# Will this change to a Trainium2 kernel pass its check?

The kernel runs 3 model parts in a row (siglip, confl, internlm) on the 8 cores of one Trainium2 chip. It is written with Tile and Bass and kept as a source tree under src/, which a build step joins into one file. The check builds it, runs it in the instruction-level simulator with the race detector on, and compares the outputs with a reference. The source before the change passes.

## The change

~~~diff
--- a/src/common/exchange.py
+++ b/src/common/exchange.py
@@ -10,4 +10,7 @@
     nc.gpsimd.remote_sem_update_broadcast(s.hello, s.sent, release=[])
 def sent(nc, s):
     nc.gpsimd.wait_ge(s.sent, 16 * s.sends)
+def window(nc, s):
+    sent(nc, s)
+    nc.gpsimd.nop().then_inc(s.window, 1)
 
--- a/src/common/sems.py
+++ b/src/common/sems.py
@@ -3,7 +3,7 @@
 vec_in1 vec_in2 vec_in3 qk_pe qk_dve qk_act v_pe
 v_act v_dve res_pe h1_act h1_dve vec_in cst_dve vec_pe vec_dve rot_pe rot_dve
 rot_act tab_pe tab_dve norm_in glu_pe glu_act glu_dve cv_pe cv_dve cv_tr
-cv_act nb_pe nb_dve ns_dve sent sent0 il_rms il_new il_pt norm_in2 y2_pe y2_act kt_pe kt_act il_pe il_dve il_act il_sq fold_dve il_fold
+cv_act window nb_pe nb_dve ns_dve sent sent0 il_rms il_new il_pt norm_in2 y2_pe y2_act kt_pe kt_act il_pe il_dve il_act il_sq fold_dve il_fold
 fold_pe fold_w fold_k hand_pe y_dve""".split()
 HALVES = ["own_pe", "own_dve", "own_act", "res_in"]
 REMOTE = ["gat0", "gat1", "sct00", "sct01", "sct10", "sct11", "conv", "yout0", "yout1", "yout2", "last", "free", "hello", "rms"]
--- a/src/prologue.py
+++ b/src/prologue.py
@@ -38,43 +38,42 @@
     wait = lambda sem, n: nc.sync.wait_ge(sem, ARRIVE * n)
     keys = lambda *r: iplan.keys(nc.sync, a, stream, ins, range(*r))
     values = lambda *r: iplan.values(nc.sync, a, stream, ins, range(*r))
-    wait(s.gat[1], 1)
+    early = lambda n: nc.sync.wait_ge(s.window, n)
+    early(1)
     splan.load_rest(nc, a, s, stream, ins)
     cplan.load_first(nc, a, stream, ins)
     cplan.load(nc, a, stream, ins, cplan.WO)
     cplan.load(nc, a, stream, ins, cplan.PW2)
     nc.sync.wait_ge(s.vec_pe, 4)
-    wait(s.sct[1][1], 1)
     keys(0, 1)
-    wait(s.gat[1], 2)
+    early(2)
     keys(1, 2)
+    values(1, 2)
     wait(s.sct[0][1], 2)
     keys(2, 3)
     cplan.load(nc, a, stream, ins, cplan.WQ)
     wait(s.sct[1][1], 2)
-    keys(3, 5)
-    wait(s.sct[0][1], 3)
-    keys(5, 7)
+    keys(3, 4)
+    early(3)
+    keys(4, 6)
+    values(2, 3)
     wait(s.gat[1], 4)
     cplan.load_gated(nc, a, s, ins, pid)
     iplan.weights(nc.sync, a, stream, ins)
-    values(0, 2)
+    values(0, 1)
+    keys(6, 8)
     cplan.load_norm(nc, a, s, ins)
-    wait(s.sct[1][1], 4)
-    keys(7, 8)
     wait(s.gat[1], 5)
     cplan.load_last(nc.sync, a, stream, ins, cplan.F2UP)
-    values(2, 3)
     wait(s.conv, 1)
     cplan.load_last(nc.sync, a, stream, ins, cplan.F2DOWN)
     wait(s.sct[1][1], 5)
-    iplan.last(nc.sync, a, stream, ins)
-    wait(s.gat[0], 6)
     values(3, 4)
     wait(s.sct[1][1], 6)
     values(4, 5)
     wait(s.gat[1], 7)
     values(5, 8)
+    iplan.last(nc.sync, a, stream, ins)
 def columns(nc, a, s, vs, vt, vc):
     ps = a.f32(7, vs.w)
     nc.tensor.wait_ge(s.col_act, 1)
--- a/src/schedule.py
+++ b/src/schedule.py
@@ -37,6 +37,7 @@
     warm(nc, a, 3, 2)
     schain.settle(nc, a, s, 1)
     own.launch(nc, a, s, 1, 0, 288)
+    exchange.window(nc, s)
     own.save(nc, a, s, 1, 0, 288)
     fold1()
     warm(nc, a, 7, 2)
@@ -55,6 +56,7 @@
     down1 = lambda h, hooks: ff.down(nc, a, s, stream, h, "f1", 10 + 4 * h, (24 + 4 * h, 20 + 4 * h, 4), cplan.F1DOWN, hooks)
     up1(0, {2: lambda: take(1), 3: lambda: go(1, 1)})
     down1(0, {0: lambda: out(1, 1)})
+    exchange.window(nc, s)
     nc.tensor.wait_ge(s.tab_dve, 3)
     key(0)
     cqkv.fold(nc, a, s, stream, C("b_q")[:, 0:3])
--- a/src/siglip/attn.py
+++ b/src/siglip/attn.py
@@ -8,6 +8,7 @@
     mix = lambda hd, h: a["mixT"][0:DH, hd, h * 256 : h * 256 + 256]
     for sem in (s.qk_dve, s.qk_act):
         nc.tensor.wait_ge(sem, 2)
+    nc.gpsimd.wait_ge(s.zero, 2)
     def fill():
         qkv.keys(nc, a, s, 1, (0, 1))
         qkv.keep_q(nc, a, s, 1)
--- a/src/siglip/plan.py
+++ b/src/siglip/plan.py
@@ -21,9 +21,9 @@
 def load_rest(nc, a, s, stream, ins):
     g = lambda n: ins[f"siglip_{n}"]
     put = lambda i, out, in_: stream.load(nc.sync, i, out, in_)
-    nc.sync.wait_ge(s.zero, 1)
+    put(UP, a["sw_up"][:, :, :], rows(g("w_up"), 9))
+    nc.sync.wait_ge(s.zero, 2)
     put(WO, a["sw_o"][0:DH, :, :], g("w_o").rearrange("(h p) n -> p h n", p=DH))
-    put(UP, a["sw_up"][:, :, :], rows(g("w_up"), 9))
     put(DOWN, a["sw_down"][:, 0:4, :], rows(g("w_down")[0:512, :], 4))
     put(DOWN_T, a["sw_down"][0:26, 4, :], g("w_down")[512:538, :])
 
--- a/src/siglip/qkv.py
+++ b/src/siglip/qkv.py
@@ -8,9 +8,9 @@
 BANKS = (4, 7, 5, 6)
 V = (2, 4)
 def clear(nc, a, s):
-    for n in ("sw_o", "qT", "kT", "mixT"):
+    for n in ("qT", "kT", "mixT", "sw_o"):
         x = nc.gpsimd.memset(a[n][64:128, :, :], 0.0)
-        n in ("sw_o", "mixT") and x.then_inc(s.zero, 1)
+        n in ("mixT", "sw_o") and x.then_inc(s.zero, 1)
 FOLD = 3
 def fold(nc, a, s, stream, part):
     t, w, ps, bias = nc.tensor, a["sw_qkv"], a.f32(FOLD, 6), a["biasA"]
@@ -50,7 +50,7 @@
             x = t.matmul(ps, w[:, i, c, hd * DH : hd * DH + DH], tokens.half(hall, c), start=c == 0, stop=c == K - 1, skip_group_check=True)
         x.then_inc(s.qk_pe, 1)
 def keep_q(nc, a, s, h):
-    nc.vector.wait_ge(s.zero, 2)
+    nc.vector.wait_ge(s.zero, 1)
     nc.vector.wait_ge(s.fold_dve, 1)
     cols = slice(h * 256, h * 256 + 256)
     for hd in range(HEADS):
@@ -58,7 +58,7 @@
         ps, b = a.f32(BANKS[hd])[0:DH, cols], a["qkvb"][0:DH, hd : hd + 1]
         nc.vector.tensor_scalar(a["qT"][0:DH, hd, cols], ps, b, SCALE, ALU.add, ALU.mult).then_inc(s.qk_dve, 1)
 def keep_k(nc, a, s):
-    nc.scalar.wait_ge(s.zero, 2)
+    nc.scalar.wait_ge(s.zero, 1)
     nc.scalar.wait_ge(s.fold_dve, 1)
     for hd in range(HEADS):
         nc.scalar.wait_ge(s.qk_pe, 5 + hd)
--- a/src/siglip/start.py
+++ b/src/siglip/start.py
@@ -1,4 +1,4 @@
-from src.common import own
+from src.common import exchange, own
 from src.siglip import entry, qkv
 from src.siglip.config import W
 def run(nc, a, s, stream, cols, columns, finish, small):
@@ -10,6 +10,7 @@
     for h in range(2):
         entry.settle(nc, a, s, h)
         own.launch(nc, a, s, h, -1, W, h == 0)
+    exchange.window(nc, s)
     qkv.clear(nc, a, s)
     qkv.scale_k(nc, a, s, stream)
     for part in range(3):
~~~

## Review

The change replaces waits on peer arrivals in src/prologue.py with waits on a new semaphore named window. Which waits and loads stand in the changed function of src/prologue.py, and which semaphores do they use?

~~~text
$ cat -n src/prologue.py | sed -n '1,80p'
1	from src.common import consts, exchange, gains, vectors
2	from src.common.exchange import ARRIVE
3	from src.confl import plan as cplan
4	from src.internlm import plan as iplan
5	from src.siglip import entry, qkv
6	from src.siglip import plan as splan
7	def first(nc, a, s, stream, ins, vs, vc, vt):
8	    pid = nc.scalar.partition_id()
9	    entry.load(nc, a, s, ins, pid)
10	    splan.vectors(vs, ins)
11	    vectors.load(nc.sync, vs, a["rowS"], s.vec_in, slice(splan.FIRST))
12	    splan.load(nc, a, stream, ins)
13	    consts.make(nc, a, s)
14	    exchange.prepare(nc, s)
15	    cplan.vectors(vc, vt, ins)
16	    iplan.vectors(vc, vt, ins)
17	    cplan.vectors_pid(vc, ins, pid)
18	    vectors.load(nc.sync, vs, a["rowS"], s.vec_in1, slice(splan.FIRST, None))
19	    vectors.load(nc.sync, vt, a["rowT"], s.vec_in3)
20	    vectors.load(nc.sync, vc, a["rowC"], s.vec_in2, slice(-cplan.PIDS))
21	    vectors.load(nc.scalar, vc, a["rowC"], s.vec_in2, slice(-cplan.PIDS, None))
22	    here = nc.sync.partition_id()
23	    nc.tensor.wait_ge(s.con_dve, 1)
24	    return here
25	def first_columns(nc, a, s, vs):
26	    ps = a.f32(7, vs.w)
27	    vectors.columns(nc, a, vs, a["rowS"], ps, (s.vec_in, 16 * splan.FIRST), s.vec_pe, slice(0, 18))
28	    nc.scalar.wait_ge(s.vec_pe, 1)
29	    nc.scalar.copy(a["biasA"][:, :], ps[:, 0:9])
30	    nc.scalar.copy(a["gainA"][:, :], ps[:, 9:18]).then_inc(s.col_act, 1)
31	def small(nc, a, s, stream, ins):
32	    for eng in (nc.scalar, nc.gpsimd):
33	        eng.wait_ge(s.gat[1], ARRIVE)
34	    gains.load(nc.gpsimd, a, s, ins)
35	    splan.load_rows(nc, a, stream, ins)
36	    cplan.load_rows(nc, a, stream, ins)
37	def bulk(nc, a, s, stream, ins, pid):
38	    wait = lambda sem, n: nc.sync.wait_ge(sem, ARRIVE * n)
39	    keys = lambda *r: iplan.keys(nc.sync, a, stream, ins, range(*r))
40	    values = lambda *r: iplan.values(nc.sync, a, stream, ins, range(*r))
41	    wait(s.gat[1], 1)
42	    splan.load_rest(nc, a, s, stream, ins)
43	    cplan.load_first(nc, a, stream, ins)
44	    cplan.load(nc, a, stream, ins, cplan.WO)
45	    cplan.load(nc, a, stream, ins, cplan.PW2)
46	    nc.sync.wait_ge(s.vec_pe, 4)
47	    wait(s.sct[1][1], 1)
48	    keys(0, 1)
49	    wait(s.gat[1], 2)
50	    keys(1, 2)
51	    wait(s.sct[0][1], 2)
52	    keys(2, 3)
53	    cplan.load(nc, a, stream, ins, cplan.WQ)
54	    wait(s.sct[1][1], 2)
55	    keys(3, 5)
56	    wait(s.sct[0][1], 3)
57	    keys(5, 7)
58	    wait(s.gat[1], 4)
59	    cplan.load_gated(nc, a, s, ins, pid)
60	    iplan.weights(nc.sync, a, stream, ins)
61	    values(0, 2)
62	    cplan.load_norm(nc, a, s, ins)
63	    wait(s.sct[1][1], 4)
64	    keys(7, 8)
65	    wait(s.gat[1], 5)
66	    cplan.load_last(nc.sync, a, stream, ins, cplan.F2UP)
67	    values(2, 3)
68	    wait(s.conv, 1)
69	    cplan.load_last(nc.sync, a, stream, ins, cplan.F2DOWN)
70	    wait(s.sct[1][1], 5)
71	    iplan.last(nc.sync, a, stream, ins)
72	    wait(s.gat[0], 6)
73	    values(3, 4)
74	    wait(s.sct[1][1], 6)
75	    values(4, 5)
76	    wait(s.gat[1], 7)
77	    values(5, 8)
78	def columns(nc, a, s, vs, vt, vc):
79	    ps = a.f32(7, vs.w)
80	    nc.tensor.wait_ge(s.col_act, 1)
~~~

The function bulk, lines 37 to 77, issues its loads on the sync queue behind waits; keys, values, last and weights come from src/internlm/plan.py. Which tiles do those loads write, and do they carry waits of their own before overwriting memory?

~~~text
$ cat -n src/internlm/plan.py | sed -n '1,80p'
1	KEY = range(40, 48)
2	VAL = range(50, 58)
3	W = range(60, 66)
4	WO = 66
5	KB, KQ, VB = 16, 8, 32
6	def vectors(vec, row, ins):
7	    for t in range(2):
8	        vec.add(f"ilm_g{t}", ins["internlm_g_a"][1024 * t : 1024 * t + 1024], 8)
9	    for n in ("cos", "sin"):
10	        row.add(n, ins[f"internlm_{n}"][0, :], starts=(0, 64))
11	def keys(eng, a, stream, ins, chunks):
12	    src = ins["internlm_k_past"].rearrange("(c b) k (q r) e -> c (b k q) (r e)", b=KB, q=KQ)
13	    for c in chunks:
14	        stream.load(eng, KEY[c], a["kTc"][:, KB * c : KB * c + KB, :].rearrange("p b e -> p (b e)"), src[c, :, :])
15	def values(eng, a, stream, ins, chunks):
16	    for c in chunks:
17	        src = ins["internlm_v_past"][KB * c : KB * c + KB].rearrange("(n z) k (p x) e -> z p (n k) (x e)", z=2, x=2)
18	        part, lo = divmod(KB * c, VB)
19	        for z in range(2):
20	            out = a[f"v{part}"][64 * z : 64 * z + 64, lo // 2 : lo // 2 + KB // 2, :, :].rearrange("p n x e -> p n (x e)")
21	            stream.load(eng, VAL[c] + 100 * (1 - z), out, src[z])
22	def weights(eng, a, stream, ins):
23	    for i, n in enumerate("qkv"):
24	        for t in range(2):
25	            src = ins[f"internlm_w_{n}"][1024 * t : 1024 * t + 1024, :].rearrange("(p c) n -> p c n", c=8)
26	            stream.load(eng, W[2 * i + t], a[f"iw_{n}"][:, 8 * t : 8 * t + 8, :], src)
27	def last(eng, a, stream, ins):
28	    stream.load(eng, WO, a["iw_o"][:, :, :], ins["internlm_w_o"].rearrange("(k p) n -> p k n", p=128))
~~~

The loads in src/internlm/plan.py write kTc, v0 onward by part, iw_q, iw_k, iw_v and iw_o through stream.load, and lines 11 to 28 show no wait. Where in src are the tiles kTc, v and iw_o placed in memory and read?

~~~text
$ grep -rnE 'kTc|"v[0-9]|f"v\{|iw_|class Stream|def load\(|sw_up|sw_o"|class .*:$' src
src/internlm/mix.py:36:                x = t.matmul(out[:, b % n : b % n + 2, :], a[f"v{part}"][:, c // 2, i, :], weights[:, b // 2, i, :, :], start=False, stop=last, skip_group_check=True)
src/internlm/mix.py:52:        x = t.matmul(ps, a["hall0"][:, r, g * 128 : g * 128 + 128], a["iw_o"][:, k, :], start=False, stop=k == 15, skip_group_check=True)
src/internlm/plan.py:14:        stream.load(eng, KEY[c], a["kTc"][:, KB * c : KB * c + KB, :].rearrange("p b e -> p (b e)"), src[c, :, :])
src/internlm/plan.py:20:            out = a[f"v{part}"][64 * z : 64 * z + 64, lo // 2 : lo // 2 + KB // 2, :, :].rearrange("p n x e -> p n (x e)")
src/internlm/plan.py:26:            stream.load(eng, W[2 * i + t], a[f"iw_{n}"][:, 8 * t : 8 * t + 8, :], src)
src/internlm/plan.py:28:    stream.load(eng, WO, a["iw_o"][:, :, :], ins["internlm_w_o"].rearrange("(k p) n -> p k n", p=128))
src/internlm/scores.py:21:        x = t.matmul(out[:, b, :], a["kTc"][:, b, :], a["qI"][:, b, :], start=b == 0, stop=b == B - 1, skip_group_check=True)
src/internlm/qkv.py:14:    for part in (a["iw_q"], a["iw_k"], a["iw_v"]):
src/internlm/qkv.py:28:        part, first = ((a["iw_q"], 0), (a["iw_q"], B), (a["iw_k"], 0), (a["iw_v"], 0))[m]
src/internlm/keys.py:5:    t, out = nc.tensor, a["kTc"][:, plan.KB * c : plan.KB * c + plan.KB, :]
src/common/arena.py:6:class Arena:
src/common/gains.py:6:def load(eng, a, s, ins):
src/common/stream.py:2:class Stream:
src/common/stream.py:8:    def load(self, eng, key, out, in_):
src/common/plan.py:47:    yield chain(94880, 128480, ("sw_qkv", BF, 128, 3, 9, 144), ("sw_o", BF, 128, 2, 1152), ("sw_up", BF, 128, 9, 538), ("sw_down", BF, 128, 5, 1152))
src/common/plan.py:48:    yield chain(94464, 102656, ("v0", BF, 128, 16, 2, 128))
src/common/plan.py:49:    yield chain(102656, 110848, ("v1", BF, 128, 16, 2, 128))
src/common/plan.py:50:    yield chain(112096, 128480, ("v2", BF, 128, 16, 2, 128), ("v3", BF, 128, 16, 2, 128))
src/common/plan.py:53:    yield chain(128480, 144864, ("iw_q", BF, 128, 16, 256), ("iw_k", BF, 128, 16, 128), ("iw_v", BF, 128, 16, 128))
src/common/plan.py:54:    yield chain(144864, 153056, ("iw_o", BF, 128, 16, 256))
src/common/plan.py:55:    yield chain(175584, SLAB, ("kTc", BF, 128, 128, 128))
src/common/vectors.py:1:class Vectors:
src/common/vectors.py:14:def load(eng, vec, row, sem, part=slice(None)):
src/common/sems.py:10:class Sems:
src/confl/plan.py:22:def load(nc, a, stream, ins, which):
src/build.py:43:class Module:
src/build.py:158:def load(name):
src/siglip/ff.py:11:    gains.bias(nc, a, s, gains.M, a.f32(7, 5), columns(a["sw_up"]), [(m, FF[m]) for m in parts], done)
src/siglip/attn.py:29:    gains.scale(nc, a, s, gains.M, lambda c: a["sg_up"][:, c, :], lambda c: a["sw_up"][:, c, :])
src/siglip/attn.py:35:    return mlp.steps(nc, a, s, h, (6 * h, 4 * h, 2 * h), D, lhs, [128, 128], a["sw_o"], ready, stream.at(plan.WO), (1, 4), banks=(2, 3, 0, 1))
src/siglip/plan.py:14:def load(nc, a, stream, ins):
src/siglip/plan.py:25:    put(WO, a["sw_o"][0:DH, :, :], g("w_o").rearrange("(h p) n -> p h n", p=DH))
src/siglip/plan.py:26:    put(UP, a["sw_up"][:, :, :], rows(g("w_up"), 9))
src/siglip/qkv.py:11:    for n in ("sw_o", "qT", "kT", "mixT"):
src/siglip/qkv.py:13:        n in ("sw_o", "mixT") and x.then_inc(s.zero, 1)
src/siglip/entry.py:4:def load(nc, a, s, ins, pid):
~~~

The grep showed src/common/plan.py lines 47 to 55 placing sw_up, v0 to v3, iw_o and kTc by byte range. Which other tiles in src/common/plan.py share those ranges?

~~~text
$ cat -n src/common/plan.py | sed -n '1,80p'
1	from concourse import mybir
2	BF, F = mybir.dt.bfloat16, mybir.dt.float32
3	SLAB = 208896
4	def chain(o, end, *items):
5	    out = {}
6	    for name, dtype, *shape in items:
7	        n = 4 if dtype == F else 2
8	        for s in shape[1:]:
9	            n *= s
10	        out[name] = (o, shape, dtype)
11	        o += -(-n // 32) * 32
12	    assert o <= end, (items[0][0], o, end)
13	    return out
14	def constants():
15	    yield chain(0, 2176, ("ident", BF, 128, 128), ("sel", BF, 128, 2, 32), ("gsum", F, 128, 128), ("selg", BF, 4, 128),
16	                ("perm", BF, 128, 128), ("fold", F, 128, 32), ("ident32", F, 128, 128), ("junk", F, 128, 8), ("ones", F, 128, 1), ("parity", F, 128, 2))
17	    yield chain(208352, 208896, ("ones1", F, 1, 128), ("eps", F, 1, 2, 2))
18	    yield chain(2176, 11072, ("biasA", BF, 128, 9), ("gainA", F, 128, 9), ("vecS", F, 128, 64),
19	                ("vecC", F, 128, 64), ("taps", F, 128, 17), ("brow", BF, 4, 8, 288), ("qkvb", F, 128, 6))
20	def owner():
21	    both = lambda name, dtype, n: ((name + "0", dtype, 128, n), (name + "1", dtype, 128, n))
22	    yield chain(11072, 22528, ("xown", F, 128, 2, 288), *both("xn", BF, 288), *both("tmp", F, 288),
23	                *both("hsend", BF, 288), ("st", F, 128, 2, 6), ("mv", F, 128, 2, 2), ("tot", F, 128, 2, 4), ("nw", F, 128, 2, 8),
24	                *both("y0_", BF, 288), *both("y1_", BF, 256), ("y2", BF, 128, 256),
25	                ("selh", BF, 128, 2, 32), ("selgh", BF, 4, 128))
26	def exchange():
27	    both = lambda name, *shape: ((name + "0", BF, *shape), (name + "1", BF, *shape))
28	    yield chain(22528, 55296, *both("hall", 128, 8, 288), *both("part", 128, 2, 1152), *both("recv", 128, 2, 1152), *both("hid", 128, 5, 256))
29	    yield chain(50176, 55296, ("y2all", BF, 128, 8, 256))
30	    yield chain(31744, 40960, ("h1", BF, 128, 9, 512))
31	    yield chain(50176, 55296, ("x64", BF, 64, 1152))
32	def scratch():
33	    yield chain(55296, 67776, ("qT", BF, 128, 2, 512), ("kT", BF, 128, 2, 512), ("V", BF, 128, 4, 144), ("P", BF, 128, 3, 512),
34	                ("PT", BF, 128, 2, 512), ("mixT", BF, 128, 2, 512), ("sm", F, 128, 4, 4))
35	    yield chain(55296, 67776, ("rowS", BF, 1, 5632))
36	    yield chain(67776, 86272, ("cs", BF, 128, 2, 4, 32), ("cexp", BF, 128, 8, 128), ("cosT", BF, 128, 512), ("sinT", BF, 128, 512),
37	                ("swap", BF, 128, 128), ("diag", BF, 128, 15, 128), ("uT", BF, 128, 526), ("qraw", BF, 128, 512), ("kraw", BF, 128, 512),
38	                ("vraw", BF, 128, 2, 256), ("rt", F, 128, 2, 256), ("sig", F, 128, 2, 256), ("cst", F, 128, 4, 6), ("cmv", F, 128, 4, 2),
39	                ("csq", F, 128, 2, 4), ("ctot", F, 128, 2, 4), ("cstall", F, 128, 8, 8), ("cn", BF, 128, 4, 128))
40	    yield chain(68288, 70336, ("inverse", BF, 128, 3, 128))
41	    yield chain(67776, 86272, ("it1", F, 128, 256), ("it2", F, 128, 128), ("rot", F, 128, 128), ("prod", F, 128, 256), ("vT", BF, 128, 128),
42	                ("vN", BF, 128, 128), ("qI", BF, 128, 128, 2), ("sT", F, 128, 256), ("im", F, 128, 6), ("isum", F, 128, 10),
43	                ("iP", F, 128, 2, 129), ("iPz", BF, 128, 2, 2, 2, 64), ("idiag", BF, 128, 2, 128), ("iPT", BF, 128, 2, 64, 2, 2), ("mixI", BF, 128, 2, 128), ("y2o", BF, 128, 256),
44	                ("rms1", F, 128, 1), ("rms", F, 128, 1), ("rscale", F, 128, 1))
45	def weights():
46	    yield chain(86272, 94464, ("normL", BF, 128, 2, 256), ("gcol", BF, 128, 41), ("bcol", BF, 128, 41), ("gain", F, 128, 41))
47	    yield chain(94880, 128480, ("sw_qkv", BF, 128, 3, 9, 144), ("sw_o", BF, 128, 2, 1152), ("sw_up", BF, 128, 9, 538), ("sw_down", BF, 128, 5, 1152))
48	    yield chain(94464, 102656, ("v0", BF, 128, 16, 2, 128))
49	    yield chain(102656, 110848, ("v1", BF, 128, 16, 2, 128))
50	    yield chain(112096, 128480, ("v2", BF, 128, 16, 2, 128), ("v3", BF, 128, 16, 2, 128))
51	    yield chain(128480, 175584, ("cw_f1up", BF, 128, 8, 512), ("cw_f1down", BF, 128, 4, 1024), ("cw_qkv", BF, 128, 3, 8, 128), ("cw_o", BF, 128, 1, 1024),
52	                ("cw_pw1", BF, 128, 2, 8, 128), ("cw_pw2", BF, 128, 1, 1024), ("cw_f2up", BF, 128, 8, 512), ("cw_f2down", BF, 128, 4, 1024))
53	    yield chain(128480, 144864, ("iw_q", BF, 128, 16, 256), ("iw_k", BF, 128, 16, 128), ("iw_v", BF, 128, 16, 128))
54	    yield chain(144864, 153056, ("iw_o", BF, 128, 16, 256))
55	    yield chain(175584, SLAB, ("kTc", BF, 128, 128, 128))
56	    yield chain(191968, 208352, ("rowT", BF, 1, 2048), ("sg_qkv", BF, 128, 3, 9, 144))
57	    yield chain(191968, 201664, ("sg_up", BF, 128, 9, 538))
58	    yield chain(175584, 191968, ("rowC", BF, 1, 4096))
59	def tables():
60	    for part in (constants, owner, exchange, scratch, weights):
61	        yield from part()
~~~

The layout gives v0 from 94464 over sw_qkv, v1 over sw_o and sw_up, kTc over rowC, rowT, sg_qkv and sg_up. Hazards: early key and value loads over these tiles, the s.zero order, window counts, a blocked gpsimd. The diff edits src/schedule.py at two places, calling exchange.window after own.launch and after down1(0). In what order do the phases run there before each call?

~~~text
$ cat -n src/schedule.py | sed -n '1,80p'
1	from concourse import mybir
2	from src import prologue
3	from src.common import exchange, gains, mlp, outputs, own, plan, vectors
4	from src.common.arena import Arena
5	from src.common.exchange import ARRIVE
6	from src.common.sems import Sems
7	from src.common.stream import Stream
8	from src.common.warm import table, warm
9	from src.confl import attn, chain, conv, ff, tables
10	from src.confl import plan as cplan
11	from src.confl import qkv as cqkv
12	from src.internlm import keys, mix, scores, spread
13	from src.internlm import qkv as iqkv
14	from src.siglip import attn as sattn
15	from src.siglip import chain as schain
16	from src.siglip import ff as sff
17	from src.siglip import start
18	ACT = mybir.ActivationFunctionType
19	BF = mybir.dt.bfloat16
20	def blocks(nc, a, s, stream, vs, vc, full):
21	    S, C = (lambda n: a["vecS"][:, vs.col[n] :]), (lambda n: a["vecC"][:, vc.col[n] :])
22	    C1 = lambda n: C(n)[:, 0:1]
23	    key = lambda c: keys.chunk(nc, a, s, stream, c, (4, 7))
24	    got = lambda h, k, factor, seeded=False: chain.collect(nc, a, s, h, k, factor, seeded)
25	    take = lambda h: chain.handover(nc, a, s, h, 1, 288)
26	    go = lambda h, k: chain.settle(nc, a, s, h, k)
27	    out = lambda h, k: own.launch(nc, a, s, h, k, 256)
28	    keep = lambda h, k: own.save(nc, a, s, h, k, 256)
29	    sattn.run(nc, a, s, stream)
30	    table(nc, a, ACT.Gelu_apprx_tanh, 0)
31	    schain.settle(nc, a, s, 0)
32	    gains.add(nc, s, gains.M, (S("b_up")[:, 0:4], a.f32(7, 4)), (S("b_up")[0:26, 4:5], a.f32(7, 5)[0:26, 4:5]))
33	    own.launch(nc, a, s, 0, 0, 288)
34	    own.save(nc, a, s, 0, 0, 288)
35	    schain.collect(nc, a, s, 1)
36	    fold1 = ff.fold(nc, a, s, stream, "f1", gains.F1, 4, cplan.F1UP, C("b_f1up")[:, 0:4])
37	    warm(nc, a, 3, 2)
38	    schain.settle(nc, a, s, 1)
39	    own.launch(nc, a, s, 1, 0, 288)
40	    own.save(nc, a, s, 1, 0, 288)
41	    fold1()
42	    warm(nc, a, 7, 2)
43	    up_bias = S("b_up")[:, 0:5]
44	    sff.up(nc, a, s, stream, 0, up_bias, {})
45	    tables.loaded(nc, s, stream)
46	    tables.expand(nc, a, s, stream, a["taps"])
47	    cqkv.clear(nc, a, s)
48	    sff.down(nc, a, s, stream, 0, {})
49	    sff.up(nc, a, s, stream, 1, up_bias, {3: lambda: take(0), 4: lambda: go(0, 1)})
50	    sff.down(nc, a, s, stream, 1, {1: lambda: out(0, 1)})
51	    table(nc, a, ACT.Silu, 1)
52	    tables.turn(nc, a, s)
53	    warm(nc, a, 3, 4)
54	    up1 = lambda h, hooks: ff.up(nc, a, s, stream, h, "f1", 10 + 4 * h, 3, C("b_f1up"), cplan.F1UP, hooks)
55	    down1 = lambda h, hooks: ff.down(nc, a, s, stream, h, "f1", 10 + 4 * h, (24 + 4 * h, 20 + 4 * h, 4), cplan.F1DOWN, hooks)
56	    up1(0, {2: lambda: take(1), 3: lambda: go(1, 1)})
57	    down1(0, {0: lambda: out(1, 1)})
58	    nc.tensor.wait_ge(s.tab_dve, 3)
59	    key(0)
60	    cqkv.fold(nc, a, s, stream, C("b_q")[:, 0:3])
61	    nc.tensor.wait_ge(s.up_act, 14)
62	    warm(nc, a, 5, 0)
63	    up1(1, {2: lambda: got(0, 2, 0.5), 3: lambda: go(0, 2)})
64	    down1(1, {})
65	    nc.gpsimd.wait_ge(s.sct[1][1], ARRIVE * 3)
66	    out(0, 2)
67	    own.seed(nc, a, s, 1, 2, 256)
68	    key(1)
69	    got(1, 2, 0.5, True)
70	    go(1, 2)
71	    nc.tensor.wait_ge(s.kt_act, 4)
72	    warm(nc, a, 10, 0)
73	    cqkv.project(nc, a, s, stream, 0, 4, C1)
74	    out(1, 2)
75	    cqkv.rotate(nc, a, s, 0)
76	    warm(nc, a, 4, 5)
77	    cqkv.project(nc, a, s, stream, 1, 4, C1)
78	    table(nc, a, ACT.Exp, 2)
79	    cqkv.rotate(nc, a, s, 1)
80	    keep(1, 2)
~~~

schedule.py lines 33, 39, 50 and 57 call own.launch ahead of the windows that the change adds there after lines 39 and 57. Which engines and semaphores does src/common/own.py use?

~~~text
$ cat -n src/common/own.py | sed -n '1,70p'
1	from concourse import mybir
2	from src.common import exchange
3	from src.common.exchange import ARRIVE
4	from src.common.rsqrt import rsqrt1
5	ALU = mybir.AluOpType
6	BANK = 5
7	BIAS = (0, 1, 4, 5, 6, 7)
8	DIRECT = ((0, 3, 4), (0, 2, 3, 4, 5))
9	HALVED = (2, 5)
10	def place(a, h, k, W):
11	    if k < 0:
12	        return a.f32(h, W)
13	    return a.f32(BANK + h, W) if k in DIRECT[h] else a["xown"][:, h, 0:W]
14	def ones(a, h, k):
15	    return (a["selh"], a["selgh"]) if k in DIRECT[h] and k in HALVED else (a["sel"], a["selg"])
16	def stat(a, h):
17	    return a.bank[BANK + h][:, 500:502]
18	def epsilon(nc, a, h, k, first):
19	    return nc.tensor.matmul(stat(a, h), a["ones1"][:, :], a["eps"][:, int(k > 0), :], start=first, stop=False, skip_group_check=True)
20	def seed(nc, a, s, h, k, W):
21	    t, ps, direct = nc.tensor, a.f32(BANK + h, W), k in DIRECT[h]
22	    t.wait_ge(s.own_dve[h], 2 * k + 2)
23	    t.wait_ge(s.own_act[h], sum(j < k for j in DIRECT[h]))
24	    if direct:
25	        t.matmul(ps, a["ident32"][:, :], a["xown"][:, h, 0:W], start=True, stop=False, skip_group_check=True)
26	    epsilon(nc, a, h, k, not direct)
27	    t.matmul(ps, ones(a, h, k)[1][:, :], a["brow"][:, BIAS[k], 0:W], start=False, stop=False, skip_group_check=True)
28	def total(nc, a, s, h, k, W):
29	    t, ps, recv, sel = nc.tensor, a.f32(BANK + h, W), a[f"recv{h}"], ones(a, h, k)[0]
30	    for u in range(2):
31	        t.wait_ge(s.sct[h][u], ARRIVE * (k + 1))
32	        for g in range(4):
33	            i = t.matmul(ps[32 * g : 32 * g + 32, :], sel[:, u, :], recv[:, u, g * W : g * W + W], start=False, stop=u == 1, skip_group_check=True)
34	    i.then_inc(s.own_pe[h], 1)
35	def add(nc, a, s, h, k, W, factor):
36	    v, x = nc.vector, a["xown"][:, h, 0:W]
37	    v.drain()
38	    v.wait_ge(s.own_pe[h], 2 * k + 2)
39	    if k not in DIRECT[h]:
40	        v.scalar_tensor_tensor(x, a.f32(BANK + h, W), factor, x, ALU.mult, ALU.add)
41	        v.drain()
42	def update(nc, a, s, h, k, W, factor=1.0):
43	    add(nc, a, s, h, k, W, factor)
44	    rows(nc, a, s, h, place(a, h, k, W))
45	def rows(nc, a, s, h, x):
46	    v, st, mv = nc.vector, a["st"][:, h, :], a["mv"][:, h, :]
47	    v.bn_stats(st, x)
48	    v.drain()
49	    v.bn_aggr(mv, st)
50	    v.drain()
51	    v.scalar_tensor_tensor(mv[:, 1:2], mv[:, 0:1], mv[:, 0:1], mv[:, 1:2], ALU.mult, ALU.add).then_inc(s.own_dve[h], 1)
52	def average(nc, a, s, h, k):
53	    nc.tensor.wait_ge(s.own_dve[h], 2 * k + 3)
54	    nc.tensor.matmul(stat(a, h), a["gsum"][:, :], a["mv"][:, h, :], start=False, stop=True, skip_group_check=True).then_inc(s.own_pe[h], 1)
55	def moments(nc, a, s, h, k):
56	    v, ps, tot = nc.vector, stat(a, h), a["tot"][:, h, :]
57	    v.wait_ge(s.own_pe[h], 2 * k + 3)
58	    v.tensor_scalar(tot[:, 2:3], ps[:, 0:1], ps[:, 0:1], ps[:, 1:2], ALU.mult, ALU.subtract)
59	    return ps[:, 0:1], rsqrt1(v, tot[:, 2:3], a["nw"][:, h, :])
60	def normalize(nc, a, s, h, k, W):
61	    mean, r = moments(nc, a, s, h, k)
62	    nc.vector.drain()
63	    nc.vector.tensor_scalar(a[f"xn{h}"][:, 0:W], place(a, h, k, W), mean, r, ALU.subtract, ALU.mult)
64	    turn(nc, a, s, h, W)
65	def turn(nc, a, s, h, W):
66	    v, xn, K = nc.vector, a[f"xn{h}"][:, 0:W], W // 32
67	    v.drain()
68	    v.transpose(a[f"hsend{h}"][:, 0:W].rearrange("p (c t) -> p c t", c=K), xn.rearrange("p (q c) -> p c q", c=K)).then_inc(s.own_dve[h], 1)
69	def save(nc, a, s, h, k, W):
70	    nc.scalar.wait_ge(s.own_dve[h], 2 * k + 4)
~~~

The diff alters the s.zero counts in src/siglip/qkv.py, with sw_o now cleared last. Which tiles do the functions of that file read and write, and on which engines?

~~~text
$ cat -n src/siglip/qkv.py | sed -n '1,80p'
1	from concourse import mybir
2	from src.common import tokens
3	from src.common.exchange import ARRIVE
4	from src.siglip import plan
5	from src.siglip.config import DH, HEADS, K, QKV, SCALE
6	ALU = mybir.AluOpType
7	ACT = mybir.ActivationFunctionType
8	BANKS = (4, 7, 5, 6)
9	V = (2, 4)
10	def clear(nc, a, s):
11	    for n in ("sw_o", "qT", "kT", "mixT"):
12	        x = nc.gpsimd.memset(a[n][64:128, :, :], 0.0)
13	        n in ("sw_o", "mixT") and x.then_inc(s.zero, 1)
14	FOLD = 3
15	def fold(nc, a, s, stream, part):
16	    t, w, ps, bias = nc.tensor, a["sw_qkv"], a.f32(FOLD, 6), a["biasA"]
17	    t.wait_ge(s.col_act, 1)
18	    t.wait_ge(*stream.at(plan.WQ + part))
19	    for hd in range(HEADS):
20	        out = ps[0:DH, 2 * part + hd : 2 * part + hd + 1]
21	        for c in range(K):
22	            x = t.matmul(out, w[:, part, c, hd * DH : hd * DH + DH], bias[:, c : c + 1], start=c == 0, stop=c == K - 1, skip_group_check=True)
23	    part == 2 and x.then_inc(s.fold_pe, 1)
24	def scale(nc, a, s, stream, i):
25	    nc.vector.wait_ge(s.col_act, 1)
26	    nc.vector.wait_ge(*stream.at(plan.WQ + i))
27	    gain = a["gainA"][:, :].unsqueeze(2).broadcast_to([128, K, QKV])
28	    nc.vector.tensor_tensor(a["sg_qkv"][:, i, :, :], a["sw_qkv"][:, i, :, :], gain, ALU.mult).then_inc(s.fold_w, 1)
29	def scale_k(nc, a, s, stream):
30	    nc.scalar.wait_ge(s.col_act, 1)
31	    nc.scalar.wait_ge(*stream.at(plan.WK))
32	    for c in range(K):
33	        x = nc.scalar.activation(a["sg_qkv"][:, 1, c, :], a["sw_qkv"][:, 1, c, :], ACT.Copy, scale=a["gainA"][:, c : c + 1])
34	    x.then_inc(s.fold_k, 1)
35	def biases(nc, a, s, cols):
36	    nc.vector.wait_ge(s.fold_pe, 1)
37	    nc.vector.tensor_tensor(a["qkvb"][0:DH, :], a.f32(FOLD, 6)[0:DH, :], cols[0:DH, 0:6], ALU.add).then_inc(s.fold_dve, 1)
38	def keys(nc, a, s, h, parts):
39	    t, hall, w = nc.tensor, a[f"hall{h}"], a["sg_qkv"]
40	    t.wait_ge(s.gat[h], ARRIVE)
41	    for g in parts:
42	        i, hd = g // 2, g % 2
43	        t.wait_ge(*((s.fold_w, 1), (s.fold_k, 1))[i])
44	        if g == 3 and h == 0:
45	            t.wait_ge(s.own_dve[1], 2)
46	        if h and not i:
47	            t.wait_ge(s.qk_dve, hd + 1)
48	        ps = a.f32(BANKS[g])[0:DH, h * 256 : h * 256 + 256]
49	        for c in range(K):
50	            x = t.matmul(ps, w[:, i, c, hd * DH : hd * DH + DH], tokens.half(hall, c), start=c == 0, stop=c == K - 1, skip_group_check=True)
51	        x.then_inc(s.qk_pe, 1)
52	def keep_q(nc, a, s, h):
53	    nc.vector.wait_ge(s.zero, 2)
54	    nc.vector.wait_ge(s.fold_dve, 1)
55	    cols = slice(h * 256, h * 256 + 256)
56	    for hd in range(HEADS):
57	        nc.vector.wait_ge(s.qk_pe, 6 * h + hd + 1)
58	        ps, b = a.f32(BANKS[hd])[0:DH, cols], a["qkvb"][0:DH, hd : hd + 1]
59	        nc.vector.tensor_scalar(a["qT"][0:DH, hd, cols], ps, b, SCALE, ALU.add, ALU.mult).then_inc(s.qk_dve, 1)
60	def keep_k(nc, a, s):
61	    nc.scalar.wait_ge(s.zero, 2)
62	    nc.scalar.wait_ge(s.fold_dve, 1)
63	    for hd in range(HEADS):
64	        nc.scalar.wait_ge(s.qk_pe, 5 + hd)
65	        ps, b = a.f32(BANKS[2 + hd])[0:DH, :], a["qkvb"][0:DH, 2 + hd : 3 + hd]
66	        nc.scalar.activation(a["kT"][0:DH, hd, :], ps, ACT.Identity, bias=b).then_inc(s.qk_act, 1)
67	def order(nc, a, s, h):
68	    eng, sem = ((nc.scalar, s.h1_act), (nc.vector, s.h1_dve))[h]
69	    out = a["h1"][:, :, h * 256 : h * 256 + 256].rearrange("p c (u r i) -> p c u r i", u=2, r=8)
70	    src = a[f"hall{h}"][:, :, :].rearrange("p r (c u i) -> p c u r i", u=2, i=16)
71	    eng.wait_ge(s.gat[h], ARRIVE)
72	    (eng.tensor_copy if h else eng.copy)(out, src).then_inc(sem, 1)
73	def values(nc, a, s, u):
74	    t, h1, w, ps = nc.tensor, a["h1"], a["sg_qkv"], a.f32(V[u % 2], QKV)
75	    t.wait_ge(s.fold_w, 2)
76	    u % 2 or t.wait_ge(s.h1_dve if u else s.h1_act, 1)
77	    if u > 1:
78	        t.wait_ge((s.v_act, s.v_dve)[u % 2], 1)
79	    for c in range(K):
80	        x = t.matmul(ps, h1[:, c, u * 128 : u * 128 + 128], w[:, 2, c, :], start=c == 0, stop=c == K - 1)
~~~

The diff adds a gpsimd wait on s.zero in src/siglip/attn.py, and line 29 there names sg_up and sw_up in a scale. When are sw_o and mixT read and written in this file?

~~~text
$ cat -n src/siglip/attn.py | sed -n '1,60p'
1	from src.common import attention, gains, mlp
2	from src.siglip import chain, ff, plan, qkv
3	from src.siglip.config import D, DH
4	def run(nc, a, s, stream):
5	    q = lambda hd, t: a["qT"][:, hd, t * 128 : t * 128 + 128]
6	    k = lambda hd: a["kT"][:, hd, :]
7	    v = lambda c, hd: a["V"][:, c, hd * DH : hd * DH + DH]
8	    mix = lambda hd, h: a["mixT"][0:DH, hd, h * 256 : h * 256 + 256]
9	    for sem in (s.qk_dve, s.qk_act):
10	        nc.tensor.wait_ge(sem, 2)
11	    def fill():
12	        qkv.keys(nc, a, s, 1, (0, 1))
13	        qkv.keep_q(nc, a, s, 1)
14	    def values():
15	        nc.tensor.wait_ge(s.qk_dve, 4)
16	        for u in range(2):
17	            qkv.values(nc, a, s, u)
18	    def rest():
19	        for u in range(2, 4):
20	            qkv.values(nc, a, s, u)
21	        nc.tensor.wait_ge(s.v_act, 2)
22	        nc.tensor.wait_ge(s.v_dve, 2)
23	    half0 = project(nc, a, s, stream, 0)
24	    attention.run(nc, a, s, 0, q, k, v, mix, lambda hd: a["qkvb"][0:DH, 4 + hd : 5 + hd], DH, 0, fill, {0: [values], 1: [rest], 8: half0[0:3], 9: half0[3:6]})
25	    mlp.down(project(nc, a, s, stream, 1), {})
26	    chain.loaded(nc, s, stream)
27	    gains.keep(nc, a, s)
28	    nc.vector.wait_ge(*stream.at(plan.UP))
29	    gains.scale(nc, a, s, gains.M, lambda c: a["sg_up"][:, c, :], lambda c: a["sw_up"][:, c, :])
30	    chain.collect(nc, a, s, 0, lambda: ff.fold(nc, a, s, stream, (0, 1), False))
31	    ff.fold(nc, a, s, stream, (2, 3, 4), True)
32	def project(nc, a, s, stream, h):
33	    lhs = lambda m, u: a["mixT"][:, m, h * 256 + u * 128 : h * 256 + u * 128 + 128]
34	    ready = [(s.at_x, 2 * h + 1), (s.at_x, 2 * h + 2)]
35	    return mlp.steps(nc, a, s, h, (6 * h, 4 * h, 2 * h), D, lhs, [128, 128], a["sw_o"], ready, stream.at(plan.WO), (1, 4), banks=(2, 3, 0, 1))
~~~

exchange.sent waits for 16 times s.sends at emission; siglip/qkv.py lines 24 to 33 read sw_qkv on vector and scalar. The own.py lines up to 70 did not show launch. Does own.launch send before the point where window waits?

~~~text
$ cat -n src/common/own.py | sed -n '69,110p'
69	def save(nc, a, s, h, k, W):
70	    nc.scalar.wait_ge(s.own_dve[h], 2 * k + 4)
71	    nc.scalar.copy(a["xown"][:, h, 0:W], place(a, h, k, W)).then_inc(s.own_act[h], 1)
72	def launch(nc, a, s, h, k, W, hold=True):
73	    nc.gpsimd.wait_ge(s.own_dve[h], 2 * k + 4)
74	    exchange.gather(nc, s, a[f"hall{h}"][:, :, 0:W], a[f"hsend{h}"][:, 0:W], s.gat[h])
75	    if hold:
76	        exchange.sent(nc, s)
~~~

vec_pe 4 is what guards the early key chunk 0 over rowC after the removed arrival wait. src/prologue.py lines 78 to 80 begin columns, which uses rowT and rowC through the vectors and is likely the source of vec_pe. Which reads raise vec_pe to 4?

~~~text
$ cat -n src/prologue.py | sed -n '78,110p'
78	def columns(nc, a, s, vs, vt, vc):
79	    ps = a.f32(7, vs.w)
80	    nc.tensor.wait_ge(s.col_act, 1)
81	    vectors.columns(nc, a, vs, a["rowS"], ps, (s.vec_in1, 16 * (len(vs.loads) - splan.FIRST)), s.vec_pe, slice(18, None))
82	    vectors.keep(nc, ps, a["vecS"][:, 0 : vs.w], (s.vec_pe, 2), s.vec_dve)
83	    for i, (vec, row, sem, out) in enumerate(((vt, "rowT", s.vec_in3, "taps"), (vc, "rowC", s.vec_in2, "vecC"))):
84	        ps = a.f32((2, 4)[i], vec.w)
85	        vectors.columns(nc, a, vec, a[row], ps, (sem, 16 * len(vec.loads)), s.vec_pe)
86	        vectors.keep(nc, ps, a[out][:, 0 : vec.w], (s.vec_pe, 3 + i), s.vec_dve)
87	    for eng in (nc.scalar, nc.vector, nc.tensor):
88	        eng.wait_ge(s.vec_dve, 3)
~~~

Window 2 and 3 rest on the chain from the tensor reads through own_pe and own_dve to gpsimd. What do collect and settle of src/siglip/chain.py emit, and do they bring the tensor engine past the attention and the fold first?

~~~text
$ grep -rnE . src/siglip/chain.py
1:from src.common import own
2:from src.siglip import plan
3:from src.siglip.config import W
4:def loaded(nc, s, stream):
5:    for load in (plan.BO, plan.BD):
6:        nc.tensor.wait_ge(*stream.at(load))
7:def collect(nc, a, s, h, before=lambda: None):
8:    own.seed(nc, a, s, h, 0, W)
9:    before()
10:    own.total(nc, a, s, h, 0, W)
11:    own.update(nc, a, s, h, 0, W)
12:def settle(nc, a, s, h):
13:    own.average(nc, a, s, h, 0)
14:    own.normalize(nc, a, s, h, 0, W)
~~~

Window 3 follows the launch of half 1 in line 57 of schedule.py. What do handover and settle of src/confl/chain.py emit, and does the vector increment that the launch awaits follow every tensor read of sg_up in sff.up?

~~~text
$ grep -rnE . src/confl/chain.py
1:from src.common import own
2:from src.confl.config import W
3:MOVES = ((0, 0, 256, 0, 0), (1, 0, 32, 0, 256), (1, 32, 224, 1, 0), (2, 0, 64, 1, 224), (2, 64, 192, 2, 0), (3, 0, 96, 2, 192), (3, 96, 160, 3, 0))
4:def collect(nc, a, s, h, k, factor, seeded=False):
5:    seeded or own.seed(nc, a, s, h, k, W)
6:    own.total(nc, a, s, h, k, W)
7:    own.update(nc, a, s, h, k, W, factor)
8:def handover(nc, a, s, h, k, Ws):
9:    v, t, x, y, ps, new = nc.vector, nc.tensor, a["xown"][:, h, :], a[f"y0_{h}"], a.f32(own.BANK + h, Ws), a.f32(7, W)
10:    own.seed(nc, a, s, h, k, Ws)
11:    own.total(nc, a, s, h, k, Ws)
12:    v.drain()
13:    v.wait_ge(s.own_pe[h], 2 * k + 2)
14:    v.tensor_tensor(y[:, :], ps, x[:, 0:Ws], own.ALU.add).then_inc(s.y_dve, 1)
15:    t.wait_ge(s.y_dve, h + 1)
16:    for g, lo, n, src, first in MOVES:
17:        i = t.matmul(new[32 * g : 32 * g + 32, lo : lo + n], a["ident"][:, 32 * src : 32 * src + 32], y[:, first : first + n], start=True, stop=True, skip_group_check=True)
18:    i.then_inc(s.hand_pe, 1)
19:    v.wait_ge(s.hand_pe, h + 1)
20:    v.tensor_copy(x[:, 0:W], new)
21:    v.drain()
22:    own.rows(nc, a, s, h, x[:, 0:W])
23:def settle(nc, a, s, h, k):
24:    own.average(nc, a, s, h, k)
25:    own.normalize(nc, a, s, h, k, W)
26:def final(nc, a, s, h, k):
27:    v, x, tmp, gain, bias = nc.vector, own.place(a, h, k, W), a[f"tmp{h}"][:, 0:W], a["normL"][:, 0, :], a["normL"][:, 1, :]
28:    v.wait_ge(s.norm_in2, 128)
29:    mean, r = own.moments(nc, a, s, h, k)
30:    v.scalar_tensor_tensor(tmp, x, mean, gain, own.ALU.subtract, own.ALU.mult)
31:    v.drain()
32:    v.scalar_tensor_tensor(a[f"y1_{h}"][:, :], tmp, r, bias, own.ALU.mult, own.ALU.add).then_inc(s.y_dve, 1)
~~~

The size of the semaphore pool stays open. The data hazards named are window order, zero order, rowC, rowT, sw_qkv, sg_qkv, sw_o, sw_up and sg_up. Does the changed kernel pass the check?

## Verdict

1. The change replaces arrival waits in bulk by s.window, which gpsimd raises after its own sends, and moves loads and the sw_o clear.
2. Previously gat and sct arrivals ordered these loads; now window 2 and 3 follow launches that wait for own_dve (own.py 73).
3. values(1,2) writes 98560 to 102656 over sw_qkv. Scale (DVE) precedes own_dve; scale_k and the PE folds reach it through fold_k, PE order and own_pe.
4. values(2,3) writes 102656 to 106752 over sw_o, and keys 4 and 5 overlap rowT, sg_qkv and sg_up. Their PE reads precede total(1,1), in handover at schedule.py 56; own_dve, then window 3, follow.
5. keys 0 keeps vec_pe 4, raised by the columns of rowC (prologue.py 83 to 86). values(3,4) waits for the fifth sct round, keys 6 and 7 for the fourth gat round; both follow siglip.
6. zero: mixT is cleared after qT and kT, so count 1 covers keep_q and keep_k; count 2 covers sw_o before its load. gpsimd increments it.
7. Deadlock: own.launch emits its gather before each window, and load_first and keys 0 to 3 precede early(3).
8. Heaviest risk is the early values over sw_qkv and sw_o; it closes. Open: the semaphore pool's size, likely sufficient.

Forecast: passes.

## The check

~~~text
tile_stack_siglip_confl_internlm.py: 42 modules, 1669 lines
Relative error of output 0 in the simulator: 3.753e-03
Relative error of output 1 in the simulator: 5.231e-03
Relative error of output 2 in the simulator: 6.570e-03
1 passed
~~~

## What the pass rests on

The changed kernel passes, with 1 passed and relative errors of 3.753e-03, 5.231e-03 and 6.570e-03. The second window wait of bulk stands ahead of the load of value chunk 1 over sw_qkv. Does the check report an unordered access if that wait is satisfied by the first window?

The wait early(2) in bulk keeps values(1, 2), which writes v0 from byte 98560 to 102656, behind the reads of sw_qkv. The DVE reads part 2, from byte 100064, in qkv.scale(2), emitted after finish. With early(1) the sync queue has vec_pe 4 and the ring waits on the scalar row loads ahead; the scalar engine reaches these after vec_dve 3, which precedes scale(2) on the DVE. Nothing read orders scale(2) before the load, so the race detector should report v0 against sw_qkv.

~~~diff
--- a/src/prologue.py
+++ b/src/prologue.py
@@ -46,7 +46,7 @@
     cplan.load(nc, a, stream, ins, cplan.PW2)
     nc.sync.wait_ge(s.vec_pe, 4)
     keys(0, 1)
-    early(2)
+    early(1)
     keys(1, 2)
     values(1, 2)
     wait(s.sct[0][1], 2)
~~~

The race detector likely raises a RaceCondition between the DMA write of v0 by values(1, 2) and the DVE read of sw_qkv part 2 in qkv.scale, while the build succeeds.

~~~text
tile_stack_siglip_confl_internlm.py: 42 modules, 1669 lines
E   concourse.bass_interp.WorkerRaceCondition: Worker process crashed during simulation: 1 (exit code 1), 2 (exit code 1), 3 (exit code 1), 4 (exit code 1), 5 (exit code 1), 6 (exit code 1), 7 (exit code 1), 8 (exit code 1)
E   Worker 1 raised bass_rust.RaceCondition: Single-core race (core 0)
E   WRITE(timed_kernel/v0_196) without proper synchronization with prior op READ(timed_kernel/sw_qkv_192) which is DVE instruction #46, but this WRITE is only synchronized with DVE instructions through #45. The current op is SDMA packets on HWDGE queue of SP (qSPDynamicHW) engines 0,1,2,3,4,5,6,7,8,9,10,11,12,13,14,15 (#29 on engine 0).
E   Prior Instruction I-521 : DVE TensorTensor wait:S[load2]>=16 out=[dt.bfloat16@timed_kernel/sg_qkv_214_set+2592:[[3888, 128], [1, 1296]]] in=[dt.bfloat16@timed_kernel/sw_qkv_192_set+2592:[[3888, 128], [1, 1296]], dt.float32@timed_kernel/gainA_107_set:[[9, 128], [1, 9], [0, 144]]] op=AluOpType.mult  update:S[fold_w]++1 layer=timed_kernel
E   Current Instruction I-645 :  SP DMACopy wait:S[load5]>=16 out=[dt.bfloat16@timed_kernel/v0_196_set+2048:[[4096, 64], [256, 8], [1, 256]]] in=[dt.bfloat16@internlm_v_past_set+262144:[[256, 64], [32768, 8], [1, 256]]] queue=qSPDynamicHW mode=Copy oob_is_err=True cce_op=AluOpType.bypass single_packet=False ant_dge_precooked=False  update:S[load5]+=16 layer=timed_kernel
E   Prior READ AP: PhysicalAccessPattern(ap=[[3888, 128], [1, 1296]], offset=2592, dtype=dt.bfloat16, dynamic_ap_info=None, memref='timed_kernel/sw_qkv_192', memsetref='timed_kernel/sw_qkv_192_set', shape_register=None, bass_ap=None)
E   Current WRITE AP: PhysicalAccessPattern(ap=[[4096, 64], [256, 8], [1, 256]], offset=2048, dtype=dt.bfloat16, dynamic_ap_info=None, memref='timed_kernel/v0_196', memsetref='timed_kernel/v0_196_set', shape_register=None, bass_ap=None)
E   Shadow view of prior READ:30
E   Shadow view of current WRITE:508
E   Prior Instruction Traceback:
E     File "test_sim_stack_siglip_confl_internlm.py", line 1161, in test_tile_stack_siglip_confl_internlm
E       _rtest()
E     File "test_sim_stack_siglip_confl_internlm.py", line 867, in test_tile_stack_siglip_confl_internlm
E       _ret = tile_stack_siglip_confl_internlm_kernel(tc, ins, outs)
E     File "src/main.py:6, in tile_stack_siglip_confl_internlm_kernel
E       schedule__run(tc, ins, outs)
E     File "src/schedule.py:170, in schedule__run
E       siglip_start__run(nc, a, s, stream, a["vecS"][:, vs.col["b_q"] :], lambda: prologue__first_columns(nc, a, s, vs), lambda: prologue__columns(nc, a, s, vs, vt, vc),
E     File "src/siglip/start.py:20, in siglip_start__run
E       siglip_qkv__scale(nc, a, s, stream, 2)
E     File "src/siglip/qkv.py:28, in siglip_qkv__scale
E       nc.vector.tensor_tensor(a["sg_qkv"][:, i, :, :], a["sw_qkv"][:, i, :, :], gain, siglip_qkv__ALU.mult).then_inc(s.fold_w, 1)
E   Current Instruction Traceback:
E     File "test_sim_stack_siglip_confl_internlm.py", line 1161, in test_tile_stack_siglip_confl_internlm
E       _rtest()
E     File "test_sim_stack_siglip_confl_internlm.py", line 867, in test_tile_stack_siglip_confl_internlm
E       _ret = tile_stack_siglip_confl_internlm_kernel(tc, ins, outs)
E     File "src/main.py:6, in tile_stack_siglip_confl_internlm_kernel
E       schedule__run(tc, ins, outs)
E     File "src/schedule.py:172, in schedule__run
E       prologue__bulk(nc, a, s, stream, ins, pid)
E     File "src/prologue.py:51, in prologue__bulk
E       values(1, 2)
E     File "src/prologue.py:40, in <lambda>
E       values = lambda *r: internlm_plan__values(nc.sync, a, stream, ins, range(*r))
E     File "src/internlm/plan.py:21, in internlm_plan__values
E       stream.load(eng, internlm_plan__VAL[c] + 100 * (1 - z), out, src[z])
E     File "src/common/stream.py:13, in load
E       eng.dma_start(out=out, in_=in_).then_inc(self.ring[i % common_stream__RING], 16)
E   caused by RuntimeError: in instruction I-645: OpDebugInfo(OpDebugInfoData { op_name: None, tensorizer_id: None, filename: Some("tile_stack_siglip_confl_internlm.py"), lineno: Some(81), bass_funcname: Some("common_stream__Stream.load"), kernel_name: Some("test_tile_stack_siglip_confl_internlm:timed_kernel"), 
E   (The other workers' errors are in this exception's `raised`, and on stderr.)
1 failed
~~~

## Why

In src/prologue.py, early(2) makes the sync queue wait for s.window at 2 before values(1, 2) writes v0 over sw_qkv. gpsimd raises window to 2 after own.launch for half 1, step 0, which waits for own_dve[1] at 4; the vector engine raises that count after qkv.scale(2) has read sw_qkv. The changed kernel passed. With early(1) in that place, worker 1 printed a RaceCondition: the v0 write was synchronized with DVE instructions through #45, while the sw_qkv read was #46. The runs do not isolate window 3, the s.zero counts or the other moved loads.

In these runs, loading value chunk 1 over sw_qkv held behind a count that follows qkv.scale(2), and failed where the write was synchronized with the DVE only through the instruction before that read.

Read before the verdict: src/prologue.py:1-80, src/internlm/plan.py:1-80, src/common/plan.py:1-80, src/schedule.py:1-80, src/common/own.py:1-70, src/siglip/qkv.py:1-80, src/siglip/attn.py:1-60, src/common/own.py:69-110, src/prologue.py:78-110.
